# Will this change to a Trainium2 kernel pass its check?

The kernel runs 3 model parts in a row (tinyllama, hgrn, minicpm2) on the 8 cores of one Trainium2 chip. It is written with Tile and Bass and kept as a source tree under src/, which a build step joins into one file. The check builds it, runs it in the instruction-level simulator with the race detector on, and compares the outputs with a reference. The source before the change passes.

## The change

~~~diff
--- a/src/common/exchange.py
+++ b/src/common/exchange.py
@@ -39,9 +39,12 @@
             self.opening.__exit__(None, None, None)
             self._open_next()
     def _settle(self, loose=LOOSE):
-        for key in list(self.unread)[: max(len(self.unread) - loose, 0)]:
-            cc, slot, count, sources = self.unread.pop(key)
-            cc.wait_inc(slot, count, acquire_for_writing=sources, block_collective=True)
+        self.free_sources(*list(self.unread)[: max(len(self.unread) - loose, 0)])
+    def free_sources(self, *names):
+        for name in names:
+            if name in self.unread:
+                cc, slot, count, sources = self.unread.pop(name)
+                cc.wait_inc(slot, count, acquire_for_writing=sources, block_collective=True)
     def finish(self):
         self._settle(0)
     def hold(self, instruction):
--- a/src/hgrn/mlp.py
+++ b/src/hgrn/mlp.py
@@ -3,22 +3,21 @@
 from src.hgrn.config import D, KT, OWNERS
 def row(cx, whole, on_pool=True):
     return norm.gathered_row(cx, cx["sums_allxg2" + whole.name][:OWNERS], D, "row4", (7,), whole.name, on_pool)
-def up(cx, part, ring, early=0):
+def up(cx, part, ring, scale=()):
     x, n = cx["xg2_all" + part.name], part.n
     hid = cx.tile("hid2", [128, 4, n], BF16, part.name)
     ktiles = [(k, x[:, k // 2, (k % 2) * n : (k % 2) * n + n]) for k in range(KT)]
-    waiting = []
     for i in (0, 2):
         ps = cx.bank([128, 2, 2, n], F32, ring)
         for j in range(2):
             for side in range(2):
                 at = side * 512 + (i + j) * 128
                 last = matmul.accumulate(cx, [(ps[:, j, side], lambda k, at=at: cx.stream.ktile("wgu2", k)[:, at : at + 128])], ktiles)
-        waiting.append((i, ps))
-        if i >= 2 * early:
-            for j, ps in waiting:
-                glu.gated(cx, ps[:], cx["row4" + part.name][:], hid[:, j : j + 2, :])
-            waiting = []
+            if j == 0:
+                yield last
+        for _ in scale:
+            pass
+        glu.gated(cx, ps[:], cx["row4" + part.name][:], hid[:, i : i + 2, :])
         yield last
 def down(cx, part, ring):
     hid, n = cx["hid2" + part.name], part.n
--- a/src/minicpm2/plan.py
+++ b/src/minicpm2/plan.py
@@ -26,7 +26,7 @@
 def _down(ins, t):
     return [(t[:], ins["minicpm2_w_down"].rearrange("(k p) n -> p k n", p=120))]
 LOADS = [
-    Load("k_past", "downB", "proj2", _past("minicpm2_k_past")),
+    Load("k_past", "downA", "proj2", _past("minicpm2_k_past")),
     Load("wq3", "tail", "qkv3", by_ktiles(KT, 320, 4, lambda ins: [(at, ins["minicpm2_w_" + x]) for at, x in ((0, "q"), (192, "k"), (256, "v"))])),
     Load("v_past", "tail", "mix", _past("minicpm2_v_past")),
     Load("wp3", "tail", "proj3", rows_192("minicpm2_w_o_own")),
--- a/src/schedule.py
+++ b/src/schedule.py
@@ -14,10 +14,10 @@
 GROUPS = (
     ("mixA", "mixB", "xg1A", "xg1 sums A", "mixC", "xg1B", "xg1 sums B", "xg1C", "xg1 sums C"),
     (
-        "part1A", "y0gA", "y0g sums A", "part1B", "part1C", "y0gB", "y0g sums B", "zA", "y0gC", "y0g sums C", "xg2A",
-        "xg2 sums A", "zB", "zT", "xg2T", "xg2 sums T", "xg2B", "xg2 sums B", "zD", "part2T", "part2A", "x3",
+        "part1A", "y0gA", "y0g sums A", "part1B", "part1C", "y0gB", "y0g sums B", "zA", "y0gC", "y0g sums C", "zB",
+        "xg2A", "zT", "xg2 sums A", "xg2T", "xg2 sums T", "xg2B", "xg2 sums B", "zD", "part2T", "part2A", "x3",
     ),
-    ("xg2D", "xg2 sums D", "m", "y0", "x4", "part2B", "part2D", "y1AB", "y2", "y1C"),
+    ("y0", "xg2D", "xg2 sums D", "m", "part2B", "x4", "part2D", "y1AB", "y2", "y1C"),
 )
 UP, DOWN = (6, 0, 1, 2), (3, 4, 5)
 ORDERED = {getattr(mybir.EngineType, e) for e in ("PE", "Activation", "DVE", "Pool", "SP")}
@@ -35,7 +35,7 @@
         with tc.manual_schedule(engines=ORDERED):
             start(cx)
             tinyllama(cx)
-            minicpm2(cx, hgrn(cx))
+            minicpm2(cx, *hgrn(cx))
             cx.exchange.finish()
 def start(cx):
     consts.warm(cx)
@@ -78,15 +78,16 @@
     some(up, 1)
     some(c, 3)
     some(up, 1)
-    go(c, up, mlp1.down(cx, A, DOWN))
+    go(c, up)
+    cx.stream.feed("k_past")
+    go(mlp1.down(cx, A, DOWN))
     some(scale, 1)
     up, summed = mlp1.up(cx, C, UP, scale), finish1.reduce(cx, A, 3)
     some(up, 2)
     cx.stream.hold(some(up, 1))
     go(summed)
 def hgrn(cx):
-    cx.stream.depth = 2
-    cx.stream.feed("k_past", "wgu2", "wd2")
+    cx.stream.feed("wgu2", "wd2")
     p2.join_ends(cx)
     go(mlp1.down(cx, B, DOWN), mlp1.down(cx, C, DOWN))
     gated, summed, turning = gates.run(cx, A, (6, 0, 1, 2, 4)), finish1.reduce(cx, B, 5), cache.turn(cx, (3, 5))
@@ -95,39 +96,40 @@
     go(gated, summed)
     some(turning, 2)
     go(scan.run(cx, A, [A]), finish1.reduce(cx, C, 3))
-    some(turning, 5)
-    a = project2.run(cx, A, A, 3)
+    some(turning, 6)
+    go(gates.run(cx, B, (6, 0, 1, 2, 4)), scan.run(cx, B, [B]))
+    a, up, sent = project2.run(cx, A, A, 3), mlp2.up(cx, A, (4, 2), mlp2.row(cx, A)), scan.run(cx, C, [TAIL, BODY])
     some(a, 2)
-    go(gates.run(cx, B, (6, 0, 1, 2, 4)), a, scan.run(cx, B, [B]), gates.run(cx, C, (5, 6, 0, 1, 2)))
-    up, sent = mlp2.up(cx, A, (4, 2), early=1), scan.run(cx, C, [TAIL, BODY])
+    go(gates.run(cx, C, (5, 6, 0, 1, 2)))
+    some(sent, 1)
+    qkv3.prepare(cx)
+    go(a, turning)
     some(up, 1)
-    some(sent, 1)
-    scale = mlp2.row(cx, A)
-    some(scale, 1)
-    qkv3.prepare(cx)
-    go(turning, scale, project2.run(cx, TAIL, C, 6), project2.run(cx, B, B, 5), up, sent)
+    go(project2.run(cx, TAIL, C, 6), project2.run(cx, B, B, 5), sent, up)
     few, down, scale = mlp2.few(cx, TAIL, (0, 1)), mlp2.down(cx, A, (2, 3, 4)), mlp2.row(cx, B)
     some(few, 1)
+    cx.stream.depth = 2
     cx.stream.feed("wq3", "v_past", "wp3")
     go(few, down)
     some(scale, 1)
-    go(finish2.reduce(cx, TAIL, TAIL, 5), scale)
-    up = mlp2.up(cx, B, (0, 1))
+    up, stored = mlp2.up(cx, B, (0, 1), scale), finish1.store(cx, 3)
     some(up, 1)
-    return up
-def minicpm2(cx, b):
+    go(finish2.reduce(cx, TAIL, TAIL, 5))
+    some(up, 2)
+    some(stored, 1)
+    return up, stored
+def minicpm2(cx, b, stored):
     asking, scored, mixed = qkv3.run(cx), scores.run(cx), mix.run(cx)
     some(asking, 1)
     cx.stream.feed("wgu3")
     go(project2.run(cx, BODY, C, 6), asking)
     some(scored, 1)
     cx.stream.feed("wd3")
-    go(b, scored, mixed)
-    scale, d, stored = mlp2.row(cx, BODY), mlp2.up(cx, BODY, (4, 5)), finish1.store(cx, 3)
+    go(b, scored, mixed, mlp2.down(cx, B, (4, 5, 6)), stored)
+    scale = mlp2.row(cx, BODY)
     some(scale, 1)
-    go(finish2.reduce(cx, A, A, 1), scale, d)
-    some(stored, 1)
-    go(project3.run(cx), mlp2.down(cx, B, (4, 5, 6)), mlp2.down(cx, BODY, (4, 5, 6)), stored)
+    go(finish2.reduce(cx, A, A, 1), mlp2.up(cx, BODY, (2, 3), scale))
+    go(project3.run(cx), mlp2.down(cx, BODY, (4, 5, 6)))
     raised = mlp3.up(cx)
     some(raised, 12)
     go(finish2.reduce(cx, B, B, 2))
--- a/src/tinyllama/mlp.py
+++ b/src/tinyllama/mlp.py
@@ -1,4 +1,5 @@
 from src.common import glu, matmul, norm, pipeline
+from src.common.chunks import C
 from src.common.ctx import ALU, BF16, F32
 from src.tinyllama.config import D, KT
 from src.tinyllama.plan import join_end
@@ -47,6 +48,8 @@
         yield last
 def down(cx, chunk, ring):
     hid, n = cx["hid1" + chunk.name], chunk.n
+    if chunk is C:
+        cx.exchange.free_sources("part1A")
     part = cx.tile("part1", [128, 8, 2, n], BF16)
     def weights(s, m, k):
         at = s * 256 + m * 128
--- a/src/tinyllama/plan.py
+++ b/src/tinyllama/plan.py
@@ -7,11 +7,11 @@
     ("gain32", 64, "in", "attn"), ("wide", 1536, "in", "attn"), ("table", 1536, "in", "attn"), ("wkv", 4096, "in", "attn"),
     ("raw", 768, "in", "attn", 2), ("both", 1536, "in", "attn", 2), ("turned", 2304, "in", "attn"), ("v", 1152, "in", "attn"),
     ("p", 1536, "in", "attn", 4), ("pT", 1536, "in", "attn", 4),
-    ("mixT", 512, "in", "upB", 3), ("mix_all", 4096, "in", "upB", 3),
+    ("mixT", 512, "in", "downB", 3), ("mix_allA", 4096, "in", "proj"), ("mix_allB", 4096, "in", "proj"), ("mix_allC", 4096, "in", "upB"),
     ("xn1", 1024, "proj", "gatesA", 3), ("xg1", 512, "proj", "gatesA", 3),
     ("xg1_allA", 4096, "in", "upA"), ("xg1_allB", 4096, "in", "upB"), ("xg1_allC", 4096, "in", "upC"),
     ("row2", 512, "upA", "upC", 3), ("hid1A", 1536, "upA", "downA"), ("hid1B", 1536, "upB", "downB"), ("hid1C", 1536, "upC", "downB"),
-    ("part1", 4096, "downA", "gatesB", 3), ("recv1A", 4096, "upA", "upC"), ("recv1B", 4096, "upA", "gatesA"), ("recv1C", 4096, "upA", "gatesA"),
+    ("part1", 4096, "downA", "gatesB", 2), ("recv1A", 4096, "upA", "upC"), ("recv1B", 4096, "upA", "gatesA"), ("recv1C", 4096, "upA", "gatesA"),
     ("y0", 512, "upC", "proj3", 3), ("y0g", 512, "upC", "tail", 3),
     ("y0g_allA", 4096, "upA", "gatesA"), ("y0g_allB", 4096, "upA", "gatesB"), ("y0g_allC", 4096, "upA", "gatesB"),
 ]
~~~

## Review

The diff reorders the engine programme in src/schedule.py, moves k_past to downA, splits mix_all and cuts part1 to 2 buffers. What group order do the lines before the change give, and how are the phases driven around these hunks?

~~~text
$ cat -n src/schedule.py | sed -n '1,80p'
1	from concourse import bass, mybir
2	from src.common import arena, consts, matmul, vectors
3	from src.common.chunks import A, ALL, B, BODY, C, TAIL
4	from src.common.ctx import BF16, F32, Ctx
5	from src.common.exchange import Exchange
6	from src.common.stream import Stream
7	from src.common.weave import run as go, some
8	from src.tinyllama import plan as p1, inputs, qkv as qkv1, attention, project as project1, mlp as mlp1, finish as finish1
9	from src.hgrn import plan as p2, gates, scan, project as project2, mlp as mlp2, finish as finish2
10	from src.minicpm2 import plan as p3, cache, qkv as qkv3, scores, mix, project as project3, mlp as mlp3, finish as finish3
11	LOADS = vectors.LOADS + p1.LOADS + p2.LOADS + p3.LOADS
12	BUFFERS = consts.BUFFERS + p1.BUFFERS + p2.BUFFERS + p3.BUFFERS + [b for load in LOADS for b in load.buffers()]
13	EXCHANGES = p1.EXCHANGES | p2.EXCHANGES | p3.EXCHANGES
14	GROUPS = (
15	    ("mixA", "mixB", "xg1A", "xg1 sums A", "mixC", "xg1B", "xg1 sums B", "xg1C", "xg1 sums C"),
16	    (
17	        "part1A", "y0gA", "y0g sums A", "part1B", "part1C", "y0gB", "y0g sums B", "zA", "y0gC", "y0g sums C", "xg2A",
18	        "xg2 sums A", "zB", "zT", "xg2T", "xg2 sums T", "xg2B", "xg2 sums B", "zD", "part2T", "part2A", "x3",
19	    ),
20	    ("xg2D", "xg2 sums D", "m", "y0", "x4", "part2B", "part2D", "y1AB", "y2", "y1C"),
21	)
22	UP, DOWN = (6, 0, 1, 2), (3, 4, 5)
23	ORDERED = {getattr(mybir.EngineType, e) for e in ("PE", "Activation", "DVE", "Pool", "SP")}
24	def run(tc, ins, outs):
25	    places = arena.solve(BUFFERS)
26	    with tc.tile_pool(name="arena", bufs=1) as sbuf, tc.psum_pool(name="banks", bufs=1) as psum:
27	        cx = Ctx(tc, dict(ins), outs, sbuf, psum, places)
28	        owned = bass.ds((cx.pid % 6) * 256, 256)
29	        for name in ("hgrn_w_o", "minicpm2_w_o"):
30	            cx.ins[name + "_own"] = cx.ins[name][:, owned]
31	        for name in vectors.OWNED:
32	            cx.ins[name + "_own"] = cx.ins[name][owned]
33	        cx.ins["tinyllama_x_own"] = cx.ins["tinyllama_x"][:, bass.ds(cx.pid * 256, 256)]
34	        cx.stream = Stream(cx, LOADS)
35	        with tc.manual_schedule(engines=ORDERED):
36	            start(cx)
37	            tinyllama(cx)
38	            minicpm2(cx, hgrn(cx))
39	            cx.exchange.finish()
40	def start(cx):
41	    consts.warm(cx)
42	    consts.identity(cx, "ident", BF16)
43	    consts.identity(cx, "ident32", F32)
44	    inputs.load(cx)
45	    cx.stream.feed("vec_rows", "wo1")
46	    cx.stream.feed("wgu1", count=4)
47	    cx.stream.feed("x_own", "own_rows", "bias_o")
48	    cx.stream.feed("wgu1", count=3)
49	    cx.stream.depth = 3
50	    cx.exchange = Exchange(cx, [[(name, EXCHANGES[name]) for name in group] for group in GROUPS])
51	def tinyllama(cx):
52	    consts.build(cx)
53	    qkv1.prepare(cx)
54	    matmul.keep_warm(cx, 7168, 4)
55	    woven = attention.run(cx)
56	    some(woven, 1)
57	    vectors.turn(cx)
58	    gates.prepare(cx)
59	    a, b, c = (project1.run(cx, chunk, n) for n, chunk in enumerate(ALL))
60	    cx.stream.hold(some(a, 1))
61	    cx.stream.feed("wgu1", count=2)
62	    go(a, woven)
63	    some(b, 3)
64	    up, scale = mlp1.up_by_rows(cx, A, (3, 4, 5)), mlp1.row(cx, A)
65	    cx.stream.hold(some(up, 1))
66	    cx.stream.feed("wgu1", "wd1", "wg2", "wp2")
67	    go(b)
68	    some(up, 6)
69	    some(scale, 1)
70	    some(up, 3)
71	    go(scale)
72	    scale = mlp1.row(cx, B)
73	    some(up, 2)
74	    some(scale, 1)
75	    some(up, 2)
76	    go(scale, up)
77	    up, scale = mlp1.up(cx, B, UP), mlp1.row(cx, C)
78	    some(up, 1)
79	    some(c, 3)
80	    some(up, 1)
~~~

schedule.py lines 14 to 39 showed the group order, and phases come from generators driven by go and some. How does exchange.py, which the diff edits, assign slots and semaphores, check the group order, and fill and drain unread?

~~~text
$ cat -n src/common/exchange.py | sed -n '1,80p'
1	from concourse import mybir
2	from concourse.replica_groups import get_cc_xor_peer_info
3	from src.common.ctx import F32
4	GROUPS = [list(range(8))]
5	ARMS = 256
6	FROM_ALL = "recv3"
7	DRAM = "dram"
8	SLOTS = 64
9	LOOSE = 6
10	ROWS = "R p f -> S p R f"
11	class Exchange:
12	    def __init__(self, cx, groups):
13	        self.cx, self.groups, self.at, self.todo, self.unread = cx, groups, -1, [], {}
14	        self._open_next()
15	    def _open_next(self):
16	        self.at += 1
17	        if self.at == len(self.groups):
18	            return
19	        cx, group = self.cx, self.groups[self.at]
20	        self.todo = [name for name, _ in group]
21	        self._settle()
22	        landing = [self._landing(*tile) for _, tiles in group for tile in tiles]
23	        slots = SLOTS if self.at == 0 else 2 * len(group)
24	        self.opening = cx.tc.collective(replica_groups=GROUPS, shared_outs=landing, sems=slots, stream=f"group{self.at % 2}")
25	        self.cc = self.opening.__enter__()
26	        self.free = list(self.cc.sems)
27	    def _landing(self, buffer, chunk, shape, dtype):
28	        cx = self.cx
29	        if buffer != DRAM:
30	            tile = cx.tile(buffer, shape, dtype, chunk)
31	            if buffer == FROM_ALL:
32	                cx.nc.gpsimd.memset(tile[:], 0.0)
33	            return tile[:]
34	        cx.live[DRAM + chunk] = cx.nc.dram_tensor(f"landing_{chunk}", list(shape), dtype)
35	        return cx[DRAM + chunk][:, :, :]
36	    def _sent(self, name):
37	        assert self.todo.pop(0) == name, name
38	        if not self.todo:
39	            self.opening.__exit__(None, None, None)
40	            self._open_next()
41	    def _settle(self, loose=LOOSE):
42	        for key in list(self.unread)[: max(len(self.unread) - loose, 0)]:
43	            cc, slot, count, sources = self.unread.pop(key)
44	            cc.wait_inc(slot, count, acquire_for_writing=sources, block_collective=True)
45	    def finish(self):
46	        self._settle(0)
47	    def hold(self, instruction):
48	        cx = self.cx
49	        gate = cx.nc.gpsimd.memset(cx.tile("tiny", [1, 1], F32)[:], 0.0)
50	        how = mybir.DependencyInfo(mybir.DependencyClass.Sync, mybir.DependencyReason.DATA)
51	        cx.tc.add_manual_dep(gate.ins, instruction.ins.name, how, reason="one exchange after the other")
52	    def send(self, name, parts, form="repeat"):
53	        assert self.todo[0] == name, (self.todo, name)
54	        self._settle()
55	        cc, arrived, read = self.cc, self.free.pop(), self.free.pop()
56	        total = 0
57	        for dst, src, pattern in parts:
58	            total += cc.remote_dma_broadcast_einops(dst, src, remote_sem=arrived, local_sem=read, **{form: pattern})
59	        cc.wait_inc(arrived, total, acquire=[dst for dst, _, _ in parts])
60	        count = len(parts) * self.cx.nc.gpsimd.remote_dma_broadcast_local_sem_inc
61	        self.unread[name] = (cc, read, count, [src for _, src, _ in parts])
62	        self._sent(name)
63	    def send_192(self, name, full, half, sent_full, sent_half):
64	        self.send(name, [(full, sent_full, ROWS), (half[0:64, 1:9], sent_half, ROWS), (half[64:128, 0:8], sent_half, ROWS)])
65	    def send_words(self, name, dst, src):
66	        self.send(name, [(dst[:].bitcast(F32), src[:].bitcast(F32), ROWS)])
67	    def send_to_rank0(self, name, dst, slot, src):
68	        assert self.todo[0] == name, (self.todo, name)
69	        cx, cc, arrived = self.cx, self.cc, self.free.pop()
70	        for arm in cx.tc.SwitchCoreId([mybir.EngineType.Pool], n=ARMS):
71	            rank = arm.logical % 8
72	            peer = _route(arm, rank, 0)
73	            for to, what in zip(slot(rank), src):
74	                cc.remote_dma(to, what, remote_sem=arrived, pid=peer.peer_pid, routing_id=peer.peer_routing_id, dma_engine_mask=peer.peer_dma_mask)
75	            if rank == 0:
76	                engines = len(src) * sum(bin(_route(arm, r, 0).peer_dma_mask).count("1") for r in range(8))
77	                cc.wait_inc(arrived, engines, acquire=[dst])
78	        self._sent(name)
79	def _route(arm, sender, receiver):
80	    return get_cc_xor_peer_info(arm.logical - arm.logical % 8 + sender, sender ^ receiver, node_id_4=arm.node_id_4)
~~~

exchange.py lines 36 to 61 showed that names must be sent in group order and that unread entries are waited on when LOOSE is exceeded. Line 30 there takes landing tiles through cx.tile. How does src/common/ctx.py, imported at line 3 there, place a tile, count its bufs and let a later one take its place?

~~~text
$ cat -n src/common/ctx.py | sed -n '1,60p'
1	from concourse import mybir
2	BF16, F32, I32 = mybir.dt.bfloat16, mybir.dt.float32, mybir.dt.int32
3	ALU, ACT = mybir.AluOpType, mybir.ActivationFunctionType
4	BANK = 2048
5	class Ctx:
6	    def __init__(self, tc, ins, outs, sbuf, psum, places):
7	        self.tc, self.nc, self.ins, self.outs = tc, tc.nc, ins, outs
8	        self.sbuf, self.psum, self.places = sbuf, psum, places
9	        self.live, self.turns = {}, {}
10	        self.pid = self.nc.sync.partition_id()
11	    def tile(self, name, shape, dtype, chunk=""):
12	        place = name + chunk if name + chunk in self.places else name
13	        offset, step, slots = self.places[place]
14	        turn = self.turns.get(place, 0)
15	        self.turns[place] = turn + 1
16	        size = 2 if dtype == BF16 else 4
17	        for n in shape[1:]:
18	            size *= n
19	        assert size <= step, f"{name}: {size} bytes in a buffer of {step}"
20	        t = self.sbuf.tile(list(shape), dtype, offset=offset + (turn % slots) * step, name=f"{name}{turn}")
21	        self.live[name + chunk] = t
22	        return t
23	    def __getitem__(self, name):
24	        return self.live[name]
25	    def bank(self, shape, dtype, ring):
26	        turn = self.turns.get(ring, 0)
27	        self.turns[ring] = turn + 1
28	        return self.psum.tile(list(shape), dtype, offset=ring[turn % len(ring)] * BANK, name=f"bank{ring[turn % len(ring)]}")
~~~

ctx.py lines 25 to 28 showed that each bank ring keeps its own turn count, so different rings can hand out one bank twice. Hazards: a half-summed bank of mlp2.up across the new yield, turning beside project2 on bank 3, arena lifetimes, part1's two buffers, group order. Which bank rings exist in the tree?

~~~text
$ grep -rnE '\.bank\(|ring=|[a-z3]+\.(run|up|down|row|few|reduce|store)\(cx.*\([0-9, ]+\)' src
src/minicpm2/mix.py:7:    ps = cx.bank([128, BLOCKS, ROWS], BF16, (0,))
src/minicpm2/mix.py:12:    new = cx.bank([SEQS, ROWS], BF16, (1,))
src/minicpm2/mix.py:18:    out = cx.bank([128, 6, 64], F32, (6,))
src/minicpm2/mix.py:32:    ps = cx.bank([64, 6, 128], BF16, (0,))
src/minicpm2/mlp.py:8:    gate, lift = (cx.bank([SEQS, HIDDEN], F32, (n,)) for n in (4, 5))
src/minicpm2/mlp.py:16:    ps = cx.bank([120, 4, SEQS], BF16, (6,))
src/minicpm2/mlp.py:23:    ps = cx.bank([128, 384], F32, (0,))
src/minicpm2/project.py:8:    banks = [cx.bank([128, SEQS], F32, (1 + m,)) for m in range(2)]
src/minicpm2/finish.py:9:    ps = cx.bank([128, 384], F32, (1,))
src/minicpm2/cache.py:9:        ps = cx.bank([128, BLOCKS * 128], BF16, ring)
src/minicpm2/scores.py:6:    ps = cx.bank([ROWS, 1024], F32, (2,))
src/minicpm2/qkv.py:27:    ps = cx.bank([SEQS, 320], F32, (0,))
src/minicpm2/qkv.py:49:    ps = cx.bank([64, 4, SEQS], BF16, (1,))
src/schedule.py:92:    gated, summed, turning = gates.run(cx, A, (6, 0, 1, 2, 4)), finish1.reduce(cx, B, 5), cache.turn(cx, (3, 5))
src/schedule.py:101:    go(gates.run(cx, B, (6, 0, 1, 2, 4)), a, scan.run(cx, B, [B]), gates.run(cx, C, (5, 6, 0, 1, 2)))
src/schedule.py:130:    go(project3.run(cx), mlp2.down(cx, B, (4, 5, 6)), mlp2.down(cx, BODY, (4, 5, 6)), stored)
src/common/norm.py:30:    ps = cx.bank([128, n], F32, ring)
src/common/norm.py:37:    ps = cx.bank([tokens, 1], F32, ring)
src/common/norm.py:51:    ps = cx.bank([tokens, 1], F32, ring)
src/common/vectors.py:28:    nc, ps = cx.nc, cx.bank([128, COUNT], BF16, (7,))
src/common/matmul.py:10:    ps = cx.bank([128, 512], F32, (bank,))
src/common/pipeline.py:4:    banks = [cx.bank(shape, F32, (b,)) for b in ring[: min(len(ring), units)]]
src/common/residual.py:7:    ps = cx.bank([128, n], F32, ring)
src/common/residual.py:22:    ps = cx.bank([1, n], F32, (7,))
src/common/residual.py:31:    ps = cx.bank([128, groups, 256], BF16, ring)
src/tinyllama/inputs.py:10:    nc, ps = cx.nc, cx.bank([128, 2 * TT, 128], BF16, (5,))
src/tinyllama/inputs.py:32:        ps = cx.bank([128, 4, 128], BF16, (0, 1, 2, 3))
src/tinyllama/mlp.py:23:    banks = [cx.bank([128, 2, 2, n], F32, (bank,)) for bank in ring]
src/tinyllama/mlp.py:40:        ps = cx.bank([128, 2, 2, n], F32, ring)
src/tinyllama/project.py:6:    ps = cx.bank([128, 2, n], F32, (bank,))
src/tinyllama/attention.py:88:        self.banks = [cx.bank([128, 2, 512], F32, (2 * pair,)) for pair in range(PAIRS)]
src/tinyllama/attention.py:105:        ps = cx.bank([128, 2, t + 1, 128], BF16, (4 + pair,))
src/tinyllama/attention.py:113:        self.mixed = self.mixed or cx.bank([128, PAIRS, 128], F32, (MIXED[t],))
src/tinyllama/qkv.py:11:    ps = cx.live[f"qkv{t}"] = cx.bank([128, 3, 128], F32, (4 + t,))
src/tinyllama/qkv.py:25:    ps = cx.live["rotated"] = cx.bank([128, 448], F32, (SWAPPED,))
src/hgrn/gates.py:14:        ps[name] = cx.bank([128, n], F32, (bank,))
src/hgrn/mlp.py:12:        ps = cx.bank([128, 2, 2, n], F32, ring)
src/hgrn/mlp.py:42:    ps = cx.bank([128, 2, 4, n], F32, (banks[0],))
src/hgrn/mlp.py:57:    ps = cx.bank([128, OWNERS, 2, n], F32, (banks[1],))
src/hgrn/project.py:8:    ps = cx.bank([128, 2, n], F32, (bank,))
~~~

The diff leaves mlp2.up for B paused while minicpm2 runs qkv3.run, imported at schedule.py line 10. Which banks does src/minicpm2/qkv.py take, what does it send, and where does it yield?

~~~text
$ cat -n src/minicpm2/qkv.py | sed -n '1,75p'
1	from src.common import norm, transpose, vectors
2	from src.common.ctx import ALU, BF16, F32
3	from src.minicpm2.config import D, GROUP, KT, OWNERS, ROWS, SEQS
4	def prepare(cx):
5	    nc = cx.nc
6	    a = cx.tile("angles3", [SEQS, 2, 32], BF16)
7	    for i, name in enumerate(("minicpm2_cos", "minicpm2_sin")):
8	        nc.scalar.dma_start(out=a[:, i, :], in_=cx.ins[name][0].partition_broadcast(SEQS))
9	    nc.gpsimd.memset(cx.tile("qz", [128, 940], BF16)[:], 0.0)
10	    for name, n in (("x3", 50), ("x4", 50), ("new_v", 64), ("p_new", ROWS)):
11	        nc.gpsimd.memset(cx.tile(name, [128, n], BF16)[:], 0.0)
12	    own = cx.tile("own3", [ROWS, SEQS], BF16)
13	    nc.gpsimd.memset(own[:], 1.0)
14	    for base, step in ((0, 1), (GROUP - 1, -1)):
15	        nc.gpsimd.affine_select(out=own[:], in_=own[:], compare_op=ALU.is_ge, fill=0.0, base=base, pattern=[[-GROUP * step, SEQS]], channel_multiplier=step)
16	def gained(cx, gathered, gain, name):
17	    h = cx.tile(name, [128, OWNERS, 2, SEQS], BF16)
18	    at = vectors.ROWS[gain]
19	    g = cx["vec"][:, at : at + KT].rearrange("p (c m) -> p c m", m=2).unsqueeze(3).to_broadcast([128, OWNERS, 2, SEQS])
20	    x = gathered[:, :OWNERS, 0:48].rearrange("p c (m t) -> p c m t", m=2)
21	    cx.nc.vector.tensor_tensor(out=h[:], in0=x, in1=g, op=ALU.mult)
22	    sums = norm.total(cx, gathered[0:SEQS, :OWNERS, 48:50].bitcast(F32))
23	    return h, norm.scale_columns(cx, sums[:], D)
24	def run(cx):
25	    nc = cx.nc
26	    h, scale = gained(cx, cx["x3_all"], "minicpm2_g_a", "h3")
27	    ps = cx.bank([SEQS, 320], F32, (0,))
28	    for k in range(KT):
29	        last = nc.tensor.matmul(ps[:], lhsT=h[:, k // 2, k % 2, :], rhs=cx.stream.ktile("wq3", k), start=k == 0, stop=k == KT - 1)
30	    flat = cx.tile("flat3", [SEQS, 5, 2, 32], F32)
31	    nc.vector.tensor_scalar(out=flat[:], in0=ps[:].rearrange("t (h s e) -> t h s e", s=2, e=32), scalar1=scale[:], scalar2=None, op0=ALU.mult)
32	    nc.gpsimd.tensor_copy(cx["new_v"][:SEQS], flat[:, 4].rearrange("t s e -> t (s e)"))
33	    turned = _rotate(cx, flat)
34	    yield last
35	    _place(cx, turned)
36	def _rotate(cx, flat):
37	    nc, a = cx.nc, cx["angles3"]
38	    cos, sin = (a[:, i, :].unsqueeze(1).to_broadcast([SEQS, 8, 32]) for i in range(2))
39	    out = cx.tile("turned3", [SEQS, 4, 2, 32], BF16)
40	    heads = flat[:, 0:4].rearrange("t h s e -> t (h s) e")
41	    straight, crossed = cx.tile("rot3", [SEQS, 4, 2, 32], F32), cx.tile("rot3", [SEQS, 4, 2, 32], F32)
42	    nc.vector.tensor_tensor(out=straight[:].rearrange("t h s e -> t (h s) e"), in0=heads, in1=cos, op=ALU.mult)
43	    nc.vector.tensor_tensor(out=crossed[:].rearrange("t h s e -> t (h s) e"), in0=heads, in1=sin, op=ALU.mult)
44	    nc.vector.tensor_tensor(out=out[:, :, 0], in0=straight[:, :, 0], in1=crossed[:, :, 1], op=ALU.subtract)
45	    nc.vector.tensor_tensor(out=out[:, :, 1], in0=straight[:, :, 1], in1=crossed[:, :, 0], op=ALU.add)
46	    return out
47	def _place(cx, turned):
48	    nc, kT, qz = cx.nc, cx["kT3"], cx["qz"]
49	    ps = cx.bank([64, 4, SEQS], BF16, (1,))
50	    for n in range(4):
51	        transpose.to_bank(cx, ps[:, n, :], [(0, turned[:, n].rearrange("t s e -> t (s e)"))])
52	    for two in range(2):
53	        rows = slice(two * 64, two * 64 + 64)
54	        to = qz[rows, two * 3 : two * 3 + 936].rearrange("p (j r) -> p j r", r=78)[:, :, 0:3]
55	        src = ps[:, 0:3, two::2].rearrange("p g j -> p j g")
56	        nc.vector.tensor_scalar(out=to, in0=src, scalar1=0.125, scalar2=None, op0=ALU.mult)
57	        nc.vector.tensor_copy(kT[rows, :, 640], ps[:, 3, two::2])
~~~

qkv.py lines 27 and 49 take bank 0 before the yield and bank 1 after it, so the second bank of the paused mlp2.up for B may be claimed. That hangs on how far some and go drive a generator. What do some and go in src/common/weave.py, imported at schedule.py line 7, do?

~~~text
$ cat -n src/common/weave.py | sed -n '1,40p'
1	def run(*stages):
2	    for stage in stages:
3	        for _ in stage:
4	            pass
5	def some(stage, units):
6	    out = None
7	    for _ in range(units):
8	        out = next(stage, None)
9	    return out
~~~

The Tile library decides what happens when a tile is placed over one with uses still to come. Which docs lines speak of overlapping tiles, releases and use after release?

~~~text
$ grep -rnE 'overlap|released|after release|deadlock|cycle' docs
(library or docs, not printed)
~~~

weave.py lines 1 to 4 run each stage to its end in turn, so asking ends before b resumes. The docs lines printed gave no rule for a later use of an overlapped tile; SKILL.md line 167 points to pool.tile with offset. Which documents state that rule?

~~~text
$ grep -rnE 'offset=N|manual offset|explicit offset|pool\.tile\(.*offset|tile.*offset.*(releas|overlap|cycle|deadlock|stale)' docs
(library or docs, not printed)
~~~

The last grep pointed to docs/trainium-docs/programming-models/02-tile.md, lines 29 and 48 to 56, as the place where overlapping offsets are described. What happens to a tile that is still written or read after a tile on its bytes gets its first write?

~~~text
$ cat -n docs/trainium-docs/programming-models/02-tile.md | sed -n '44,100p'
(library or docs, not printed)
~~~

02-tile.md line 48 showed that the first write on a tile's bytes waits for the last use of earlier tiles there, and line 62 names a deadlock. Which places in src/ hand the ring (0, 1) to ctx.bank, which decides whether up's second bank is 0 or 1?

~~~text
$ grep -rnE '\(0, 1\)|\(4, 2\)|\bUP\b|\bring\b.*=|bank\(.*ring|down\(cx|DOWN' src
src/minicpm2/mlp.py:21:def down(cx):
src/minicpm2/cache.py:9:        ps = cx.bank([128, BLOCKS * 128], BF16, ring)
src/minicpm2/qkv.py:14:    for base, step in ((0, 1), (GROUP - 1, -1)):
src/schedule.py:22:UP, DOWN = (6, 0, 1, 2), (3, 4, 5)
src/schedule.py:77:    up, scale = mlp1.up(cx, B, UP), mlp1.row(cx, C)
src/schedule.py:81:    go(c, up, mlp1.down(cx, A, DOWN))
src/schedule.py:83:    up, summed = mlp1.up(cx, C, UP, scale), finish1.reduce(cx, A, 3)
src/schedule.py:91:    go(mlp1.down(cx, B, DOWN), mlp1.down(cx, C, DOWN))
src/schedule.py:102:    up, sent = mlp2.up(cx, A, (4, 2), early=1), scan.run(cx, C, [TAIL, BODY])
src/schedule.py:109:    few, down, scale = mlp2.few(cx, TAIL, (0, 1)), mlp2.down(cx, A, (2, 3, 4)), mlp2.row(cx, B)
src/schedule.py:115:    up = mlp2.up(cx, B, (0, 1))
src/schedule.py:130:    go(project3.run(cx), mlp2.down(cx, B, (4, 5, 6)), mlp2.down(cx, BODY, (4, 5, 6)), stored)
src/schedule.py:136:    go(raised, mlp3.down(cx))
src/common/norm.py:28:def row_broadcast(cx, scale, name, ring, chunk="", by=1.0):
src/common/norm.py:30:    ps = cx.bank([128, n], F32, ring)
src/common/norm.py:35:def gathered_row(cx, sums, dim, name, ring, chunk, on_pool=True):
src/common/norm.py:37:    ps = cx.bank([tokens, 1], F32, ring)
src/common/norm.py:51:    ps = cx.bank([tokens, 1], F32, ring)
src/common/ctx.py:25:    def bank(self, shape, dtype, ring):
src/common/ctx.py:27:        self.turns[ring] = turn + 1
src/common/ctx.py:28:        return self.psum.tile(list(shape), dtype, offset=ring[turn % len(ring)] * BANK, name=f"bank{ring[turn % len(ring)]}")
src/common/stream.py:20:        self.ring = [cx.tc.alloc_semaphore(f"weights{i}") for i in range(RING)]
src/common/pipeline.py:4:    banks = [cx.bank(shape, F32, (b,)) for b in ring[: min(len(ring), units)]]
src/common/residual.py:7:    ps = cx.bank([128, n], F32, ring)
src/common/residual.py:31:    ps = cx.bank([128, groups, 256], BF16, ring)
src/tinyllama/mlp.py:23:    banks = [cx.bank([128, 2, 2, n], F32, (bank,)) for bank in ring]
src/tinyllama/mlp.py:35:def up(cx, chunk, ring, scale=()):
src/tinyllama/mlp.py:40:        ps = cx.bank([128, 2, 2, n], F32, ring)
src/tinyllama/mlp.py:48:def down(cx, chunk, ring):
src/hgrn/mlp.py:6:def up(cx, part, ring, early=0):
src/hgrn/mlp.py:12:        ps = cx.bank([128, 2, 2, n], F32, ring)
src/hgrn/mlp.py:23:def down(cx, part, ring):
~~~

The grep showed ring (0, 1) only at schedule.py lines 109 (mlp2.few, which takes single banks) and 115, so up's second bank is 1. Open beside it: send order, a tile's phase, and the engine of the transposes. Which lines send, transpose to a bank, and fit arena places?

~~~text
$ grep -rnE 'exchange\.|def to_bank|nc\.tensor\.(transpose|matmul)|def gated|raise |assert |in1=ps|in0=ps|PHASES|"downB"' src
src/minicpm2/mix.py:25:                nc.tensor.matmul(out[32 * i : 32 * i + 3, q, :], lhsT=weights[:, 3 * b : 3 * b + 3], rhs=values, start=k == 0, stop=k == BLOCKS)
src/minicpm2/mix.py:39:    cx.exchange.send_192("m", cx["m_full"], cx["m_half"], mA[:], mB[:])
src/minicpm2/mlp.py:11:            last = nc.tensor.matmul(ps[:], lhsT=h[:, k // 2, k % 2, :], rhs=cx.stream.ktile("wgu3", k)[:, at : at + HIDDEN], start=k == 0, stop=k == KT - 1)
src/minicpm2/mlp.py:27:            nc.tensor.matmul(ps[32 * i : 32 * i + SEQS, :], lhsT=hid[:, k, :], rhs=cx.stream.ktile("wd3", k)[:, i * 384 : i * 384 + 384], start=k == 0, stop=k == 3)
src/minicpm2/project.py:20:    cx.exchange.send_words("x4", cx["x4_all"], x4)
src/minicpm2/plan.py:29:    Load("k_past", "downB", "proj2", _past("minicpm2_k_past")),
src/minicpm2/finish.py:7:    cx.exchange.send_to_rank0("y2", recv[:], lambda r: [recv[rows, r] for rows in groups], [cx["part3"][rows] for rows in groups])
src/minicpm2/finish.py:11:        nc.tensor.matmul(ps[:], lhsT=cx["ident"][:], rhs=recv[:, r, :], start=r == 0, stop=r == 7)
src/minicpm2/finish.py:16:        nc.tensor.matmul(ps[32 * i : 32 * i + SEQS, at : at + 128], lhsT=lhsT, rhs=cx["ident"][:], start=False, stop=False)
src/minicpm2/scores.py:9:            nc.tensor.matmul(ps[:, lo:hi], lhsT=qz[:, 72 * j : 72 * j + 72], rhs=kT[:, j, lo:hi], start=j == 0, stop=j == PAIRS - 1)
src/minicpm2/qkv.py:29:        last = nc.tensor.matmul(ps[:], lhsT=h[:, k // 2, k % 2, :], rhs=cx.stream.ktile("wq3", k), start=k == 0, stop=k == KT - 1)
src/minicpm2/qkv.py:31:    nc.vector.tensor_scalar(out=flat[:], in0=ps[:].rearrange("t (h s e) -> t h s e", s=2, e=32), scalar1=scale[:], scalar2=None, op0=ALU.mult)
src/schedule.py:39:            cx.exchange.finish()
src/common/transpose.py:2:def to_bank(cx, ps, blocks, at=0):
src/common/transpose.py:6:        cx.nc.tensor.transpose(ps[at : at + m, offset : offset + k], src, cx["ident"][p : p + k, p : p + k])
src/common/norm.py:31:    nc.tensor.matmul(ps[:], lhsT=scale[:].to_broadcast([n, 128]), rhs=cx["ident32"][:n, :n], start=True, stop=True)
src/common/norm.py:38:    nc.tensor.matmul(ps[:], lhsT=sums, rhs=cx["ones32"][:senders, 0:1], start=True, stop=True)
src/common/norm.py:42:        nc.vector.tensor_scalar(out=lifted[:], in0=ps[:], scalar1=dim * EPS, scalar2=None, op0=ALU.add)
src/common/norm.py:53:        nc.tensor.matmul(ps[:], lhsT=squares[:, i], rhs=cx["ones"][:], start=i == 0, stop=i == m - 1)
src/common/ctx.py:19:        assert size <= step, f"{name}: {size} bytes in a buffer of {step}"
src/common/arena.py:11:    assert len({r[1] for r in rows}) == len(rows), "two buffers share a name"
src/common/arena.py:20:    raise AssertionError(f"no room: {min(tops)}; needed by stage {_needed(rows)}")
src/common/stream.py:53:        raise IndexError((name, k))
src/common/vectors.py:32:        nc.tensor.transpose(ps[:, at : at + rows], t[:], cx["ident"][:rows, :rows])
src/common/matmul.py:7:            done = cx.nc.tensor.matmul(ps, lhsT=weights(k), rhs=rhs, start=start, stop=stop)
src/common/matmul.py:13:        cx.nc.tensor.matmul(ps[:, :n], lhsT=cx["ident"][:], rhs=cx["warm"][:, :n], start=True, stop=True)
src/common/exchange.py:37:        assert self.todo.pop(0) == name, name
src/common/exchange.py:53:        assert self.todo[0] == name, (self.todo, name)
src/common/exchange.py:68:        assert self.todo[0] == name, (self.todo, name)
src/common/glu.py:5:    nc.vector.tensor_tensor(out=pre[:rows], in0=ps, in1=scale, op=ALU.mult)
src/common/glu.py:7:def gated(cx, ps, scale, out):
src/common/glu.py:11:    nc.vector.tensor_tensor(out=pre[:].rearrange("p m s t -> p (m s) t"), in0=ps.rearrange("p m s t -> p (m s) t"), in1=by, op=ALU.mult)
src/common/glu.py:14:def gated_split(cx, ps, scale, out):
src/common/glu.py:17:    nc.vector.tensor_tensor(out=pre[:], in0=ps[0:64], in1=scale[0:64], op=ALU.mult)
src/common/glu.py:19:    nc.vector.tensor_tensor(out=lift[:], in0=ps[64:128], in1=scale[64:128], op=ALU.mult)
src/common/timeline.py:5:    "downB",
src/common/pipeline.py:18:                    last = nc.tensor.matmul(bank[:, j], lhsT=weights(u, j, k), rhs=rhs, start=i == 0, stop=i == len(ktiles) - 1)
src/common/residual.py:9:        nc.tensor.matmul(ps[:], lhsT=cx["ident"][:], rhs=received[:, r, :], start=r == 0, stop=r == 7)
src/common/residual.py:10:    nc.vector.tensor_tensor(out=out, in0=ps[:].rearrange("p (m t) -> p m t", m=2), in1=residual, op=ALU.add)
src/common/residual.py:19:    cx.exchange.send(name + chunk.name, [(every[:], sent[:].rearrange("p m t -> p (m t)"), ROWS)])
(67 lines in all)
~~~

The grep showed the transposes at transpose.py line 6 and the matmuls at matmul.py line 7, both on nc.tensor, and sends with assertions on their names. Placement could fail first: arena.py line 20 raises. How does src/common/arena.py fit the changed lifetimes, and can these lines tell whether they fit?

~~~text
$ cat -n src/common/arena.py | sed -n '1,60p'
1	import random
2	from src.common.timeline import STAGE
3	LIMIT = 207 * 1024
4	ALIGN = 32
5	TRIES = 4000
6	def solve(buffers):
7	    rows = []
8	    for name, size, first, last, *slots in buffers:
9	        step, slots = -(-size // ALIGN) * ALIGN, slots[0] if slots else 1
10	        rows.append((step * slots, name, STAGE[first], STAGE[last], step, slots))
11	    assert len({r[1] for r in rows}) == len(rows), "two buffers share a name"
12	    tops = []
13	    for seed in range(TRIES):
14	        shuffle = random.Random(seed)
15	        weight = {r[1]: r[0] * (r[3] - r[2] + 2) * shuffle.uniform(0.4, 1.0) for r in rows}
16	        places, top = _place(sorted(rows, key=lambda r: (-weight[r[1]], r[1])))
17	        if top <= LIMIT:
18	            return places
19	        tops.append(top)
20	    raise AssertionError(f"no room: {min(tops)}; needed by stage {_needed(rows)}")
21	def _place(rows):
22	    placed, places = [], {}
23	    for total, name, first, last, step, slots in rows:
24	        at = 0
25	        for low, high in sorted((o, o + t) for o, t, f, l in placed if f <= last and first <= l):
26	            if at + total <= low:
27	                break
28	            at = max(at, high)
29	        placed.append((at, total, first, last))
30	        places[name] = (at, step, slots)
31	    return places, max(o + t for o, t, _, _ in placed)
32	def _needed(rows):
33	    return {stage: sum(r[0] for r in rows if r[2] <= n <= r[3]) for stage, n in STAGE.items()}
~~~

arena.py lines 6 to 20 try 4000 seeded orders against 207 KiB, and these lines do not show whether the changed lifetimes fit, so that hazard stays open, as do the send order and part1's reuse. The bank 1 hazard was followed on both sides. Does the check stop on a cycle of waits there?

## Verdict

1. The change adds a yield to mlp2.up after j == 0, between the two halves of a bank. For B, some(up, 1) and then some(up, 2) stop it at i == 2, j == 0.
2. ctx.py lines 25 to 28 count turns per ring. The grep shows ring (0, 1) only at schedule.py lines 109 and 115; hgrn/mlp.py lines 42 and 57 use it as single banks. Up for B therefore takes bank 0, then bank 1, and pauses with bank 1 half summed.
3. Before, one some(up, 1) stopped after glu.gated had read bank 0, and no bank was half summed.
4. Now minicpm2 runs asking to its end before b (weave.py lines 1 to 4). qkv.py line 27 takes bank 0, whose reader is already issued. Line 49 takes bank 1, and its transposes run on nc.tensor (transpose.py line 6).
5. By 02-tile.md line 48 the first transpose waits for the last use of the old bank 1 tile, which is glu.gated. That needs the j == 1 matmuls (matmul.py line 7), which stand behind the transpose on the ordered PE queue: a cycle.
6. Open: arena fit (arena.py lines 13 to 20), send order (exchange.py line 53), turning and project2 on bank 3, and part1 with two buffers. Each weighs less than step 5, since no line read makes one fire.

Forecast: deadlock.

## The check

~~~text
tile_stack_tinyllama_hgrn_minicpm2.py: 42 modules, 1575 lines
E   concourse.bass_interp.DeadlockException: Deadlock detected!
E   Tile wd3.00_4134 (needed by I-7099, InstRemoteWaitInc from src/common/stream.py:39) is waiting for a slot of tag 'offset=47168 bytes=12288 bufs=1 align_bytes=32' of pool 'arena' (bufs=1); live tiles on the bytes of that tag's free slots: turned30_3969.
E   Tile bank1_4092 (needed by I-4093, InstMatmult from src/common/transpose.py:6) is waiting for a slot of tag 'offset=2048 bytes=2048 bufs=1 align_bytes=32' of pool 'banks' (bufs=1); all of that tag's slots are held by bank1_3608.
E   If the tiles on a line above must be live at the same time, raise bufs= for their tag or give some of them another tag.
E   If tiles on the same bytes must be live at the same time, give one of them other bytes, for example with offset= or a larger ring window.
Core 0 deadlocked waiting for tile slot wd3.00_4134 (space=SB, bytes=1572864, tag=Some("offset=47168 bytes=12288 bufs=1 align_bytes=32_arena_95")) in I-7099
Core 0 deadlocked waiting for tile slot bank1_4092 (space=PSUM, bytes=262144, tag=Some("offset=2048 bytes=2048 bufs=1 align_bytes=32_banks_98")) in I-4093
(cores stuck: [0]; every core's waits and its program are in check.log)
1 failed
~~~

## Finding the cause

The check shows a Tile build deadlock: bank1_4092, wanted by the transpose of transpose.py line 6, waits for bank1_3608. What is the whole sequence in the changed schedule.py from the feeding of wq3 to raised, and which rings lie between up's pause and its resumption?

~~~text
$ cat -n src/schedule.py | sed -n '86,142p'
86	    some(up, 2)
87	    cx.stream.hold(some(up, 1))
88	    go(summed)
89	def hgrn(cx):
90	    cx.stream.feed("wgu2", "wd2")
91	    p2.join_ends(cx)
92	    go(mlp1.down(cx, B, DOWN), mlp1.down(cx, C, DOWN))
93	    gated, summed, turning = gates.run(cx, A, (6, 0, 1, 2, 4)), finish1.reduce(cx, B, 5), cache.turn(cx, (3, 5))
94	    some(gated, 2)
95	    some(summed, 1)
96	    go(gated, summed)
97	    some(turning, 2)
98	    go(scan.run(cx, A, [A]), finish1.reduce(cx, C, 3))
99	    some(turning, 6)
100	    go(gates.run(cx, B, (6, 0, 1, 2, 4)), scan.run(cx, B, [B]))
101	    a, up, sent = project2.run(cx, A, A, 3), mlp2.up(cx, A, (4, 2), mlp2.row(cx, A)), scan.run(cx, C, [TAIL, BODY])
102	    some(a, 2)
103	    go(gates.run(cx, C, (5, 6, 0, 1, 2)))
104	    some(sent, 1)
105	    qkv3.prepare(cx)
106	    go(a, turning)
107	    some(up, 1)
108	    go(project2.run(cx, TAIL, C, 6), project2.run(cx, B, B, 5), sent, up)
109	    few, down, scale = mlp2.few(cx, TAIL, (0, 1)), mlp2.down(cx, A, (2, 3, 4)), mlp2.row(cx, B)
110	    some(few, 1)
111	    cx.stream.depth = 2
112	    cx.stream.feed("wq3", "v_past", "wp3")
113	    go(few, down)
114	    some(scale, 1)
115	    up, stored = mlp2.up(cx, B, (0, 1), scale), finish1.store(cx, 3)
116	    some(up, 1)
117	    go(finish2.reduce(cx, TAIL, TAIL, 5))
118	    some(up, 2)
119	    some(stored, 1)
120	    return up, stored
121	def minicpm2(cx, b, stored):
122	    asking, scored, mixed = qkv3.run(cx), scores.run(cx), mix.run(cx)
123	    some(asking, 1)
124	    cx.stream.feed("wgu3")
125	    go(project2.run(cx, BODY, C, 6), asking)
126	    some(scored, 1)
127	    cx.stream.feed("wd3")
128	    go(b, scored, mixed, mlp2.down(cx, B, (4, 5, 6)), stored)
129	    scale = mlp2.row(cx, BODY)
130	    some(scale, 1)
131	    go(finish2.reduce(cx, A, A, 1), mlp2.up(cx, BODY, (2, 3), scale))
132	    go(project3.run(cx), mlp2.down(cx, BODY, (4, 5, 6)))
133	    raised = mlp3.up(cx)
134	    some(raised, 12)
135	    go(finish2.reduce(cx, B, B, 2))
136	    ab, last = finish2.store(cx, (A, B), 3), finish3.run(cx)
137	    some(ab, 1)
138	    go(raised, mlp3.down(cx))
139	    some(last, 1)
140	    d = finish2.store(cx, (C,), 4)
141	    go(finish2.reduce(cx, BODY, BODY, 2))
142	    some(d, 1)
~~~

The schedule lines show that stored (ring 3), project2 (ring 6), asking and one step of scored lie between the pause at line 118 and the resumption at line 128. qkv.py line 23 calls norm.scale_columns. Which banks do the functions of src/common/norm.py take?

~~~text
$ cat -n src/common/norm.py | sed -n '20,70p'
20	    y = y0[:].bitcast(F32)
21	    for slope, top in ((0.703952253, 0.703952253 * 2.38924456), (0.5, 1.5)):
22	        square, rest, better = (cx.tile("tiny", shape, F32) for _ in range(3))
23	        nc.vector.tensor_tensor(out=square[:], in0=y, in1=y, op=ALU.mult)
24	        nc.vector.scalar_tensor_tensor(out=rest[:], in0=square[:], scalar=-slope, in1=x[:], op0=ALU.mult, op1=ALU.mult)
25	        nc.vector.scalar_tensor_tensor(out=better[:], in0=rest[:], scalar=top, in1=y, op0=ALU.add, op1=ALU.mult)
26	        y = better[:]
27	    return better
28	def row_broadcast(cx, scale, name, ring, chunk="", by=1.0):
29	    nc, n = cx.nc, scale.shape[0]
30	    ps = cx.bank([128, n], F32, ring)
31	    nc.tensor.matmul(ps[:], lhsT=scale[:].to_broadcast([n, 128]), rhs=cx["ident32"][:n, :n], start=True, stop=True)
32	    out = cx.tile(name, [128, n], F32, chunk)
33	    nc.scalar.mul(out[:], ps[:], by)
34	    return out
35	def gathered_row(cx, sums, dim, name, ring, chunk, on_pool=True):
36	    nc, (senders, tokens) = cx.nc, sums.shape
37	    ps = cx.bank([tokens, 1], F32, ring)
38	    nc.tensor.matmul(ps[:], lhsT=sums, rhs=cx["ones32"][:senders, 0:1], start=True, stop=True)
39	    if on_pool:
40	        scale, by = cx.tile("tiny", [tokens, 1], F32), dim**0.5
41	        lifted = cx.tile("tiny", [tokens, 1], F32)
42	        nc.vector.tensor_scalar(out=lifted[:], in0=ps[:], scalar1=dim * EPS, scalar2=None, op0=ALU.add)
43	        nc.gpsimd.tensor_tensor(out=scale[:], in0=lifted[:], in1=cx["power"][:tokens], op=ALU.pow)
44	    else:
45	        scale, by = scale_columns(cx, ps[:], dim), 1.0
46	    yield
47	    row_broadcast(cx, scale, name, ring, chunk, by)
48	    yield
49	def square_sums(cx, squares, out, ring):
50	    nc, m, tokens = cx.nc, squares.shape[1], squares.shape[2]
51	    ps = cx.bank([tokens, 1], F32, ring)
52	    for i in range(m):
53	        nc.tensor.matmul(ps[:], lhsT=squares[:, i], rhs=cx["ones"][:], start=i == 0, stop=i == m - 1)
54	    nc.vector.tensor_copy(out, ps[:])
55	def total(cx, parts):
56	    out = cx.tile("tiny", [parts.shape[0], parts.shape[2]], F32)
57	    cx.nc.vector.tensor_reduce(out=out[:], in_=parts.rearrange("p r n -> p n r"), axis=mybir.AxisListType.X, op=ALU.add)
58	    return out
~~~

norm.py lines 28 to 39 use the ring they get, which is 7 in hgrn/mlp.py, and scale_columns takes no bank. Ring (0, 4) would avoid bank 1. Where does store yield, and which lines of residual.py hold tiles across yields?

~~~text
$ grep -rnE 'def |yield|cx\.tile\(|cx\.bank\(|exchange\.send|residual\.' src/common/residual.py
5:def reduce_received(cx, received, residual, out, ring):
7:    ps = cx.bank([128, n], F32, ring)
11:def with_gain(cx, chunk, x, gain, name):
13:    sent = cx.tile(name, [128, 2, n], BF16)
17:def gather(cx, chunk, sent, name):
19:    cx.exchange.send(name + chunk.name, [(every[:], sent[:].rearrange("p m t -> p (m t)"), ROWS)])
20:def send_sums(cx, chunk, name):
22:    ps = cx.bank([1, n], F32, (7,))
25:    sums = cx.tile("sums", [1, n], F32)
27:    cx.exchange.send(f"{name} sums {chunk.name}", [(cx["sums_all" + name + chunk.name][:], sums[:], "R p f -> S (R p) f")])
28:def store(cx, name, cols, out, owners, ring):
30:    own = cx.tile("y_own", [128, groups, 256], BF16)
31:    ps = cx.bank([128, groups, 256], BF16, ring)
39:        cx.exchange.send_to_rank0(name, every[:, :, :], lambda r: [every[r]], [sent])
43:        cx.exchange.send_to_rank0(name, every[:], lambda r: [every[:, r]], [sent])
45:    yield
51:    yield
~~~

residual.py lines 28 to 51 show that store takes its bank and sends before its first yield, so bank 3 is not held half summed across it. store and row run in other stages now: which buffer lifetimes do the plans state for y_own, hid2, row4, turned3, wd3 and their neighbours?

~~~text
$ grep -rnE '"y_own"|"hid2|"row4|"turned3|"wd3"|"h3"|"flat3"|"y0|"tiny"|"part2|"wgu3"|"proj3"|"tail"|"qkv3"' src
src/minicpm2/mlp.py:11:            last = nc.tensor.matmul(ps[:], lhsT=h[:, k // 2, k % 2, :], rhs=cx.stream.ktile("wgu3", k)[:, at : at + HIDDEN], start=k == 0, stop=k == KT - 1)
src/minicpm2/mlp.py:27:            nc.tensor.matmul(ps[32 * i : 32 * i + SEQS, :], lhsT=hid[:, k, :], rhs=cx.stream.ktile("wd3", k)[:, i * 384 : i * 384 + 384], start=k == 0, stop=k == 3)
src/minicpm2/plan.py:7:    ("h3", KT * 24 * 2, "qkv3", "qkv3"), ("flat3", 1280, "qkv3", "qkv3"), ("angles3", 128, "proj2", "qkv3"),
src/minicpm2/plan.py:8:    ("rot3", 1024, "qkv3", "qkv3", 3), ("turned3", 512, "qkv3", "qkv3"), ("new_v", 128, "proj2", "mix"),
src/minicpm2/plan.py:12:    ("m_full", 384, "qkv3", "proj3"), ("m_half", 448, "qkv3", "proj3"),
src/minicpm2/plan.py:13:    ("xn3", 192, "proj3", "proj3"), ("sq3", 96, "proj3", "proj3"), ("x4", 100, "proj2", "fin3"), ("x4_all", 832, "qkv3", "fin3"),
src/minicpm2/plan.py:15:    ("part3", 768, "up3", "fin3"), ("y2", 768, "fin3", "fin3"), ("recv3", 6144, "qkv3", "fin3"),
src/minicpm2/plan.py:30:    Load("wq3", "tail", "qkv3", by_ktiles(KT, 320, 4, lambda ins: [(at, ins["minicpm2_w_" + x]) for at, x in ((0, "q"), (192, "k"), (256, "v"))])),
src/minicpm2/plan.py:31:    Load("v_past", "tail", "mix", _past("minicpm2_v_past")),
src/minicpm2/plan.py:32:    Load("wp3", "tail", "proj3", rows_192("minicpm2_w_o_own")),
src/minicpm2/plan.py:33:    Load("wgu3", "qkv3", "up3", by_ktiles(KT, 960, 1, lambda ins: [(0, ins["minicpm2_w_gate"]), (480, ins["minicpm2_w_up"])])),
src/minicpm2/plan.py:34:    Load("wd3", "scores", "up3", [([120, 4, 1536], _down)]),
src/minicpm2/qkv.py:26:    h, scale = gained(cx, cx["x3_all"], "minicpm2_g_a", "h3")
src/minicpm2/qkv.py:30:    flat = cx.tile("flat3", [SEQS, 5, 2, 32], F32)
src/minicpm2/qkv.py:39:    out = cx.tile("turned3", [SEQS, 4, 2, 32], BF16)
src/schedule.py:17:        "part1A", "y0gA", "y0g sums A", "part1B", "part1C", "y0gB", "y0g sums B", "zA", "y0gC", "y0g sums C", "zB",
src/schedule.py:18:        "xg2A", "zT", "xg2 sums A", "xg2T", "xg2 sums T", "xg2B", "xg2 sums B", "zD", "part2T", "part2A", "x3",
src/schedule.py:20:    ("y0", "xg2D", "xg2 sums D", "m", "part2B", "x4", "part2D", "y1AB", "y2", "y1C"),
src/schedule.py:124:    cx.stream.feed("wgu3")
src/schedule.py:127:    cx.stream.feed("wd3")
src/common/norm.py:6:    mean = cx.tile("tiny", shape, F32)
src/common/norm.py:11:    lifted, out = cx.tile("tiny", [rows, n], F32), cx.tile("tiny", [rows, n], F32)
src/common/norm.py:17:    guess, y0 = cx.tile("tiny", shape, I32), cx.tile("tiny", shape, I32)
src/common/norm.py:22:        square, rest, better = (cx.tile("tiny", shape, F32) for _ in range(3))
src/common/norm.py:40:        scale, by = cx.tile("tiny", [tokens, 1], F32), dim**0.5
src/common/norm.py:41:        lifted = cx.tile("tiny", [tokens, 1], F32)
src/common/norm.py:56:    out = cx.tile("tiny", [parts.shape[0], parts.shape[2]], F32)
src/common/consts.py:15:    ("tiny", 32, FIRST, LAST, 40),
src/common/consts.py:16:    ("sums", 512, "proj", "proj3", 4),
src/common/consts.py:17:    ("sums_all", 512, FIRST, "proj3", 10),
src/common/consts.py:18:    ("pre", 2048, "upA", "proj3", 2),
src/common/consts.py:19:    ("side", 512, "upA", "proj3", 2),
src/common/consts.py:20:    ("lift", 256, "upA", "proj3", 2),
src/common/consts.py:21:    ("sq", 512, "proj", "qkv3", 3),
src/common/consts.py:22:    ("y_own", 1536, "proj2", LAST, 2),
src/common/exchange.py:52:        gate = cx.nc.gpsimd.memset(cx.tile("tiny", [1, 1], F32)[:], 0.0)
src/common/timeline.py:9:    "tail",
src/common/timeline.py:10:    "qkv3", "scores", "mix", "proj3",
src/common/softmax.py:7:    low = cx.tile("tiny", list(scores.shape[:2]), F32)
src/common/softmax.py:12:    total = cx.tile("tiny", list(low.shape), F32)
(75 lines in all)
~~~

The plans give turned3 the stage qkv3 and wd3 a start at scores, so wd3 waits for turned30 behind the stuck transposes. Sharing of the other buffers was not worked through there. Does a ring without bank 1 for mlp2.up of B clear both waits and let the check finish?

The message names bank1_4092, needed by I-4093 at transpose.py line 6, waiting for bank 1, which bank1_3608 holds. In hgrn, mlp2.up for B takes ring (0, 1) at schedule.py line 115, so i == 2 gets bank 1. The change's new yield after j == 0, with some(up, 2) at line 118, pauses it there with the j == 1 matmuls and glu.gated still to come. minicpm2 runs asking to its end at line 125, where qkv.py line 49 claims bank 1, and b resumes at line 128. The transposes wait for glu.gated on the old tile, and its matmuls follow them on the PE queue. wd3.00 waits for turned30, which those transposes read, so it is a consequence. The new yield after j == 0, which leaves bank 1 half summed on ring (0, 1), set it off.

~~~diff
--- a/src/schedule.py
+++ b/src/schedule.py
@@ -112,7 +112,7 @@
     cx.stream.feed("wq3", "v_past", "wp3")
     go(few, down)
     some(scale, 1)
-    up, stored = mlp2.up(cx, B, (0, 1), scale), finish1.store(cx, 3)
+    up, stored = mlp2.up(cx, B, (0, 4), scale), finish1.store(cx, 3)
     some(up, 1)
     go(finish2.reduce(cx, TAIL, TAIL, 5))
     some(up, 2)
~~~

The build likely gets past both named waits, since stored, finish2, project2, asking and scored take banks 3, 5, 6, 7, 0, 1 and 2 but not 4 while b is paused. The check then likely passes; a second fault in the later arena or send order remains possible.

~~~text
tile_stack_tinyllama_hgrn_minicpm2.py: 42 modules, 1575 lines
Relative error of output 0 in the simulator: 5.338e-03
Relative error of output 1 in the simulator: 7.062e-03
Relative error of output 2 in the simulator: 7.231e-03
1 passed
~~~

## Why

In src/schedule.py the changed hgrn pauses mlp2.up for B after j == 0 of its second bank, which ring (0, 1) places in bank 1. Before b resumes, asking runs to its end, and src/minicpm2/qkv.py line 49 claims bank 1. Its transposes wait for bank1_3608, whose remaining matmuls and glu.gated are issued after them. Tile's scheduler stopped the build, naming bank1_4092 held up by bank1_3608; wd3.00 also waited, for turned30, which those transposes read. Changing only that ring to (0, 4) gave a pass, with the new yield and some(up, 2) kept.

For B, pausing half summed on bank 1 failed where asking claimed that bank before the resumption; pausing after glu.gated, as before the change, and pausing half summed on bank 4 both held.

Read before the verdict: src/schedule.py:1-80, src/common/exchange.py:1-80, src/common/ctx.py:1-60, src/minicpm2/qkv.py:1-75, src/common/weave.py:1-40, docs/trainium-docs/programming-models/02-tile.md:44-100, src/common/arena.py:1-60.
